# Will this change to a Trainium2 kernel pass its check?

The kernel runs 4 model parts in a row (aimv2, gmlpb, mamba370, rnnt) on the 8 cores of one Trainium2 chip. It is written with Tile and Bass and kept as a source tree under src/, which a build step joins into one file. The check builds it, runs it in the instruction-level simulator with the race detector on, and compares the outputs with a reference. The source before the change passes.

## The change

~~~diff
--- a/src/aimv2/dense.py
+++ b/src/aimv2/dense.py
@@ -60,7 +60,7 @@
         dense_in.gelu_first(k, counts, banks)
         for _ in range(2):
             turned = turn.copy(nc.vector, k.dve)
-        last = warm(k, k.bank[4], 9)
+        last = warm(k, k.bank[4], 14)
         finished(k, ["wposT", "bank0", "bank1"], turned, (k.pe, last))
         finished(k, "bank2", (k.act, done[2]), (k.pe, last))
 
--- a/src/mamba370/sequence.py
+++ b/src/mamba370/sequence.py
@@ -1,5 +1,5 @@
 from src.aimv2.down import down_rest
-from src.common.feed import Feed
+from src.common.feed import Feed, warm
 from src.common.section import behind, finished, section
 from src.mamba370 import link
 from src.mamba370.mix import Mix
@@ -30,27 +30,27 @@
         p.conv(0)
         got, copied = link.links(k, [(k.dve, p.u[3]), (k.act, mix.rows), *p.evac.values()], [k.bank[1], k.bank[2], k.bank[0]])
         p.conv(1)
+        k.dve.hold(nc.tensor, mix.columns)
+        p.gate(0, k.bank[7])
         mix.fade(1)
         mix.join(0)
-        k.dve.hold(nc.tensor, mix.columns)
-        vd = link.values(k, p.u[1], k.bank[7])
         k.dve.hold(nc.tensor, got)
         k.act.hold(nc.tensor, copied)
-        p.gate(0, k.bank[1])
+        vd = link.values(k, p.u[1], k.bank[1])
         mix.acc = k.bank[3:5]
-        k.dve.hold(nc.tensor, p.u[1])
         mix.product(0, vd)
         mix.spread(2)
+        mix.fade(2)
         mix.join(1)
-        mix.fade(2)
+        mix.product(1, vd)
+        mix.spread(3)
+        mix.fade(3)
         p.gate(1, k.bank[2])
         k.stream.release("wf", k.pe, k.pe.n)
-        mix.product(1, vd)
-        mix.spread(3)
         mix.join(2)
         first = mix.finish(0, nc.gpsimd, k.pool)
-        mix.fade(3)
         mix.product(2, vd)
+        warm(k, k.bank[0], 4)
         mix.join(3)
         mix.product(3, vd)
         end = mix.finish(1, nc.vector, k.dve)
--- a/src/rnnt/last.py
+++ b/src/rnnt/last.py
@@ -1,5 +1,5 @@
 from src.common.dims import LN_EXP, SIGMOID
-from src.common.feed import Feed
+from src.common.feed import Feed, warm
 from src.common.section import behind, finished, section
 from src.mamba370 import own
 from src.rnnt.drive import drive
@@ -30,6 +30,7 @@
         def between(i):
             if rest.take(2) < 2:
                 k.stream.issue("rdn1")
+                warm(k, k.bank[3], 4)
             if i == 6:
                 half.append(residual(k, 0, k.dve.n))
         def after(i):
--- a/src/rnnt/mlp.py
+++ b/src/rnnt/mlp.py
@@ -1,4 +1,5 @@
 from src.common.dims import ACT, ALU, BF16
+from src.common.feed import warm
 from src.common.norms import rstd
 from src.common.vectors import column
 from src.rnnt.loop import mm
@@ -27,6 +28,7 @@
     nc, pe, act, dve, st = k.nc, k.pe, k.act, k.dve, k["rstats"]
     rows = st[:, 0:4].rearrange("p (h s) -> p s h", s=2)
     mean, spread = st[:, 4:6], st[:, 6:8]
+    warm(k, k.bank[3], 3)
     dve.hold(nc.tensor)
     c = pe(nc.tensor.matmul(k.bank[1][:, 0:2], k["fold4"][:], rows[:, 0], start=True, stop=True))
     pe.hold(nc.vector, c)
@@ -38,6 +40,7 @@
     dve.hold(nc.vector)
     dve.hold(nc.tensor, dve(nc.vector.tensor_tensor(spread, spread, rows[:, 1], ALU.add)))
     c = pe(nc.tensor.matmul(k.bank[1][:, 0:2], k["fold4"][:], spread, start=True, stop=True))
+    warm(k, k.bank[3], 4)
     act.hold(nc.vector, rstd(k, st[:, 20:22], k.bank[1][:, 0:2], [(pe, c)]))
     for h in range(2):
         last = nc.vector.tensor_scalar(k["rhn"][:, h, :], k["x3"][:, h, :], st[:, 4 + h:5 + h], st[:, 20 + h:21 + h], ALU.subtract, ALU.mult)
~~~

## Review

The change reorders work in src/mamba370/sequence.py, adds warm calls on bank 0 there and on bank 3 in src/rnnt/last.py and src/rnnt/mlp.py, and raises the count of the warm on bank 4 in src/aimv2/dense.py from 9 to 14. The question is what order src/mamba370/sequence.py has before the change and which holds stand in it.

~~~text
$ cat -n src/mamba370/sequence.py | sed -n '1,80p'
1	from src.aimv2.down import down_rest
2	from src.common.feed import Feed
3	from src.common.section import behind, finished, section
4	from src.mamba370 import link
5	from src.mamba370.mix import Mix
6	from src.mamba370.project import Project, in_order
7	from src.mamba370.steps import running_sum, softplus, step_sizes
8	EXP = "exp_and_others"
9	def sequence(k):
10	    nc = k.nc
11	    with section(k, "mamba_sequence"):
12	        p = Project(k, k.bank[1:3], k.bank[3:5])
13	        for lane, c in in_order(k):
14	            lane.hold(nc.tensor, c)
15	        ready = step_sizes(k, k.bank[7])
16	        k.pe.hold(nc.sync)
17	        k.stream.issue("mwo10")
18	        nc.scalar.preload_act_table_set(EXP)
19	        p.tile(2, nc.vector, k.dve)
20	        ready = softplus(k, ready)
21	        p.tile(3, nc.scalar, k.act)
22	        p.tile(0, nc.vector, k.dve)
23	        mix = Mix(k, k.bank[5:7], running_sum(k, ready, k.bank[7], k.bank[0]))
24	        p.conv(2)
25	        p.tile(1, nc.scalar, k.act)
26	        mix.spread(0)
27	        p.conv(3)
28	        mix.fade(0)
29	        mix.spread(1)
30	        p.conv(0)
31	        got, copied = link.links(k, [(k.dve, p.u[3]), (k.act, mix.rows), *p.evac.values()], [k.bank[1], k.bank[2], k.bank[0]])
32	        p.conv(1)
33	        mix.fade(1)
34	        mix.join(0)
35	        k.dve.hold(nc.tensor, mix.columns)
36	        vd = link.values(k, p.u[1], k.bank[7])
37	        k.dve.hold(nc.tensor, got)
38	        k.act.hold(nc.tensor, copied)
39	        p.gate(0, k.bank[1])
40	        mix.acc = k.bank[3:5]
41	        k.dve.hold(nc.tensor, p.u[1])
42	        mix.product(0, vd)
43	        mix.spread(2)
44	        mix.join(1)
45	        mix.fade(2)
46	        p.gate(1, k.bank[2])
47	        k.stream.release("wf", k.pe, k.pe.n)
48	        mix.product(1, vd)
49	        mix.spread(3)
50	        mix.join(2)
51	        first = mix.finish(0, nc.gpsimd, k.pool)
52	        mix.fade(3)
53	        mix.product(2, vd)
54	        mix.join(3)
55	        mix.product(3, vd)
56	        end = mix.finish(1, nc.vector, k.dve)
57	        finished(k, "send5", (k.dve, end), (k.pool, first))
58	        behind(k)
59	        k.stream.issue("mwo11")
60	        Feed(down_rest(k, k.bank[0])).drain()
~~~

The old order gates through bank 1 after values on bank 7 and holds p.u[1] before product 0; the changed one swaps these banks and drops that hold. The question is what spread, fade, join, product and finish in src/mamba370/mix.py write, read and wait for.

~~~text
$ cat -n src/mamba370/mix.py | sed -n '1,80p'
1	from src.common.dims import A, AB, ACT, ALU, CORES, STEPS
2	from src.common.lanes import Ring
3	from src.mamba370.config import BEHIND, HEAD
4	class Mix:
5	    def __init__(self, k, banks, sums):
6	        self.k, self.ring, (self.rows, self.columns) = k, Ring(banks), sums
7	        self.scaled, self.read, self.exp, self.joined = {}, {}, {}, {}
8	    def spread(self, h):
9	        k, nc = self.k, self.k.nc
10	        bank = self.ring.take(nc.tensor)
11	        k.act.hold(nc.tensor, self.rows)
12	        c = k.pe(nc.tensor.matmul(bank[:], k["identf"][0:4, h:h + 1].to_broadcast([4, 128]), k["run"][:], start=True, stop=True))
13	        self.scaled[h] = (bank, c)
14	    def fade(self, h):
15	        k, nc, rc, i = self.k, self.k.nc, self.k["runc"], h % 2
16	        bank, c = self.scaled[h]
17	        k.pe.hold(nc.vector, c)
18	        k.dve.hold(nc.vector, self.columns)
19	        k.dve.hold(nc.scalar, self.columns)
20	        if h:
21	            k.act.hold(nc.vector, self.exp[h - 1][0])
22	        for a in range(4):
23	            last = nc.vector.tensor_scalar(k["dg"][:, a, :], bank[:, 128 * a:128 * a + 128], rc[:, a, h:h + 1], 0.0, ALU.add, ALU.min)
24	        n = k.dve(last)
25	        k.pe.hold(nc.scalar, c)
26	        k.dve.hold(nc.scalar, max(n, self.joined.get(h - 2, 0)))
27	        diag = k.act(nc.scalar.activation(k[f"fdd{i}"][:], k["dg"][:], ACT.Exp))
28	        for a, (lo, cols) in enumerate(BEHIND):
29	            last = nc.scalar.activation(k[f"fdo{i}"][:, lo:lo + cols], bank[:, 128 * a + 128:512], ACT.Exp, bias=rc[:, a, h:h + 1])
30	        self.exp[h] = (diag, k.act(last))
31	        self.ring.give((k.act, self.exp[h][1]))
32	    def join(self, h):
33	        k, nc, i = self.k, self.k.nc, h % 2
34	        k.act.hold(nc.vector, self.exp[h][1])
35	        if h > 1:
36	            k.pe.hold(nc.vector, self.read[h - 2])
37	        k.dve(nc.vector.tensor_tensor(k[f"ltd{i}"][:], k[f"fdd{i}"][:], k["gtd"][:], ALU.mult))
38	        self.joined[h] = k.dve(nc.vector.tensor_tensor(k[f"lto{i}"][:], k[f"fdo{i}"][:], k["gto"][:], ALU.mult))
39	    def product(self, h, ready):
40	        k, nc, i = self.k, self.k.nc, h % 2
41	        out = self.acc[h // 2][HEAD * i:HEAD * i + HEAD, :]
42	        k.dve.hold(nc.tensor, max(self.joined[h], ready))
43	        for a in range(4):
44	            last = nc.tensor.matmul(out[:, 128 * a:128 * a + 128], k["vd"][:, a, h, :], k[f"ltd{i}"][:, a, :], start=a == 0, stop=False, skip_group_check=True)
45	            if a < 3:
46	                lo, cols = BEHIND[a]
47	                last = nc.tensor.matmul(out[:, 128 * a + 128:512], k["vd"][:, a, h, :], k[f"lto{i}"][:, lo:lo + cols], start=False, stop=a == 2, skip_group_check=True)
48	        self.read[h] = k.pe(last)
49	    def finish(self, f, engine, lane):
50	        k, nc, mix, send, zs = self.k, self.k.nc, self.k["mix"], self.k["send5"], self.k["zs"]
51	        k.pe.hold(nc.vector, self.read[2 * f + 1])
52	        if f:
53	            k.pool.hold(nc.vector)
54	        c = k.dve(nc.vector.scalar_tensor_tensor(mix[:], k["u"][:, f, :], k["skip"][:, f:f + 1], self.acc[f][:], ALU.mult, ALU.add))
55	        k.dve.hold(engine, c)
56	        view = lambda t: t.rearrange("p (i c j) -> p c i j", i=STEPS, c=CORES)
57	        lane(engine.tensor_tensor(send[:, :, f, 0:A].rearrange("p c (i j) -> p c i j", i=STEPS), view(mix[:, 0:480]), view(zs[:, f, 0:480]), ALU.mult))
58	        view = lambda t: t.rearrange("p (c j) -> p c j", c=CORES)
59	        return lane(engine.tensor_tensor(send[:, :, f, A:AB], view(mix[:, 480:512]), view(zs[:, f, 480:512]), ALU.mult))
~~~

The sequence file showed the old order of holds; the body of gate is still unseen. The question is what tile, conv and gate in src/mamba370/project.py do with their banks, which engine sets p.u and p.evac, and which waits they issue.

~~~text
$ cat -n src/mamba370/project.py | sed -n '1,80p'
1	from src.common.dims import A, AB, ACT, ALU, CORES, STEPS
2	from src.common.lanes import Ring
3	from src.mamba370.config import VAL, Z
4	def in_order(k):
5	    nc, recv, hT = k.nc, k["recv4"], k["mhT"]
6	    k.pool(nc.gpsimd.memset(k["pre"][:, :, 0:4], 0.0))
7	    ready = []
8	    for t, (engine, lane) in enumerate(((nc.vector, k.dve), (nc.scalar, k.act), (nc.vector, k.dve), (nc.gpsimd, k.pool))):
9	        copy = engine.copy if engine is nc.scalar else engine.tensor_copy
10	        ready.append((lane, lane(copy(hT[:, t, 0:480].rearrange("p (i c j) -> p i c j", i=STEPS, c=CORES), recv[:, :, t, 0:A].rearrange("p c (i j) -> p i c j", i=STEPS)))))
11	    ready.append((k.dve, k.dve(nc.vector.tensor_copy(hT[:, :, 480:512].rearrange("p k (c j) -> p k c j", c=CORES), recv[:, :, :, A:AB].rearrange("p c k j -> p k c j")))))
12	    return ready
13	class Project:
14	    def __init__(self, k, banks, conv_banks):
15	        self.k, self.ring, self.conv_ring, self.evac, self.turned = k, Ring(banks), Ring(conv_banks), {}, 0
16	        self.u, self.last = {}, {}
17	    def dense(self, bank, lo, m):
18	        k = self.k
19	        for kt in range(4):
20	            last = k.nc.tensor.matmul(bank[0:m, :], k["wf"][:, kt, lo:lo + m], k["mhT"][:, kt, :], start=kt == 0, stop=kt == 3)
21	        return k.pe(last)
22	    def tile(self, f, engine, lane):
23	        k, bank = self.k, self.ring.take(self.k.nc.tensor)
24	        c = self.dense(bank, VAL + 128 * f, 128)
25	        k.pe.hold(engine, c)
26	        copy = engine.copy if engine is k.nc.scalar else engine.tensor_copy
27	        n = lane(copy(k["pre"][:, f, 4:516], bank[:]))
28	        self.ring.give((lane, n))
29	        self.evac[f] = (lane, n)
30	    def conv(self, f):
31	        k, nc, bank = self.k, self.k.nc, self.conv_ring.take(self.k.nc.tensor)
32	        lane, n = self.evac[f]
33	        lane.hold(nc.tensor, n)
34	        for j in range(4):
35	            last = nc.tensor.matmul(bank[:], k["dtap"][:, 4 * f + j, :], k["pre"][:, f, 1 + j:513 + j], start=j == 0, stop=j == 3)
36	        self.u[f] = self.silu(k["u"][:, f, :], bank, k.pe(last))
37	        self.conv_ring.give((k.dve, self.u[f]))
38	    def gate(self, f, bank):
39	        c = self.dense(bank, Z + 128 * f, 128)
40	        return self.silu(self.k["zs"][:, f, :], bank, c)
41	    def silu(self, out, bank, ready):
42	        k, th = self.k, self.k[f"th{self.turned % 2}"]
43	        k.pe.hold(k.nc.scalar, ready)
44	        k.dve.hold(k.nc.scalar, self.last.get(self.turned % 2, 0))
45	        c = k.act(k.nc.scalar.activation(th[:], bank[:], ACT.Tanh))
46	        k.act.hold(k.nc.vector, c)
47	        self.last[self.turned % 2] = n = k.dve(k.nc.vector.scalar_tensor_tensor(out, th[:], 1.0, bank[:], ALU.add, ALU.mult))
48	        self.turned += 1
49	        return n
~~~

The sequence file showed link.links and link.values taking banks; their bodies are still unseen. The question is which banks each writes, who copies them out, and what got and copied count in src/mamba370/link.py.

~~~text
$ cat -n src/mamba370/link.py | sed -n '1,80p'
1	from src.common.dims import ALU, BF16
2	from src.mamba370.config import BEHIND, T
3	def values(k, ready, bank):
4	    nc, pe, dve = k.nc, k.pe, k.dve
5	    dve.hold(nc.tensor, ready)
6	    ps = bank[:].bitcast(BF16)
7	    for r in range(4):
8	        for f in range(2):
9	            last = nc.tensor.transpose(ps[:, 256 * r + 128 * f:256 * r + 128 * f + 128], k["u"][:, f, 128 * r:128 * r + 128], k["ident"][:])
10	    pe.hold(nc.vector, pe(last))
11	    dve.hold(nc.vector)
12	    dt = k["dtc"][:].rearrange("p r h -> p (r h)").unsqueeze(2).to_broadcast([128, 16, 64])
13	    return dve(nc.vector.tensor_tensor(k["vd"][:].rearrange("p r h e -> p (r h) e"), ps.rearrange("p (g e) -> p g e", e=64), dt, ALU.mult))
14	def links(k, ready, banks):
15	    nc, pe, dve, act = k.nc, k.pe, k.dve, k.act
16	    for lane, c in ready:
17	        lane.hold(nc.tensor, c)
18	    places = ((banks[0], 0), (banks[1], 0), (banks[2], 0), (banks[1], 384))
19	    counts = {}
20	    for a in (0, 2, 1, 3):
21	        bank, at = places[a]
22	        t0 = 128 * a
23	        counts[a] = pe(nc.tensor.matmul(bank[:, at:at + T - t0], k["u"][:, 2, t0:t0 + 128], k["u"][:, 3, t0:T], start=True, stop=True))
24	    for a in (0, 2, 1, 3):
25	        bank, at = places[a]
26	        pe.hold(nc.vector, counts[3] if a == 1 else counts[a])
27	        last = dve(nc.vector.tensor_tensor(k["gtd"][:, a, :], bank[:, at:at + 128], k["causal"][:], ALU.mult))
28	    dve.hold(nc.scalar, last)
29	    for a in range(3):
30	        bank, at = places[a]
31	        lo, n = BEHIND[a]
32	        copied = act(nc.scalar.copy(k["gto"][:, lo:lo + n], bank[:, at + 128:at + 128 + n]))
33	    return last, copied
~~~

The sequence file showed Feed imported from src/common/feed.py, and the change imports warm from it too. The question is what warm writes, which operands it reads, and what it returns or waits for.

~~~text
$ cat -n src/common/feed.py | sed -n '1,80p'
1	class Feed:
2	    def __init__(self, *pieces):
3	        self.queue = list(pieces)
4	    def add(self, *pieces):
5	        self.queue += pieces
6	    def take(self, n=1):
7	        for i in range(n):
8	            while self.queue:
9	                try:
10	                    next(self.queue[0])
11	                    break
12	                except StopIteration:
13	                    self.queue.pop(0)
14	            else:
15	                return i
16	        return n
17	    def drain(self):
18	        while self.take():
19	            pass
20	def warm(k, bank, n, columns=512):
21	    for _ in range(n):
22	        last = k.nc.tensor.matmul(bank[:, 0:columns], k["ones"][:], k["ones"][:, 0:1].to_broadcast([128, columns]), start=True, stop=True)
23	    return k.pe(last)
~~~

Those files showed that product holds vd and joined on PE, link.values holds u[1], and warm holds no lane of its own before it writes a bank and counts once on k.pe. Open hazards: readers of banks 0 and 3 at each warm, bank 7 readers before gate, same-engine reads, lane counts. The question is how src/common/lanes.py counts, waits and rings.

~~~text
$ cat -n src/common/lanes.py | sed -n '1,80p'
1	class Lane:
2	    def __init__(self, tc, name):
3	        self.sem, self.n, self.seen = tc.alloc_semaphore(name), 0, {}
4	    def restart(self):
5	        self.n, self.seen = 0, {}
6	    def __call__(self, inst, by=1):
7	        inst.then_inc(self.sem, by)
8	        self.n += by
9	        return self.n
10	    def dma(self, inst):
11	        return self(inst, 16)
12	    def hold(self, engine, count=None):
13	        count = self.n if count is None else count
14	        if count > self.seen.get(engine.engine, 0):
15	            engine.wait_ge(self.sem, count)
16	            self.seen[engine.engine] = count
17	class Ring:
18	    def __init__(self, items):
19	        self.items, self.turn = list(items), -1
20	        self.credit = [None] * len(self.items)
21	    def restart(self):
22	        self.credit = [None] * len(self.items)
23	    def take(self, *engines):
24	        self.turn += 1
25	        credit = self.credit[self.turn % len(self.items)]
26	        for lane, count in credit or ():
27	            for engine in engines:
28	                lane.hold(engine, count)
29	        return self.items[self.turn % len(self.items)]
30	    def give(self, *credit, back=0):
31	        self.credit[(self.turn - back) % len(self.items)] = credit
~~~

Those files left open who reads bank 7 and bank 0 before gate 0 and before the warm on bank 0. The question is which engines read the banks in step_sizes, softplus and running_sum, and what rows and columns count in src/mamba370/steps.py.

~~~text
$ cat -n src/mamba370/steps.py | sed -n '1,80p'
1	from src.common.dims import ACT, ALU
2	from src.mamba370.config import DT, T
3	def wide(t):
4	    return t.unsqueeze(1).to_broadcast([128, 4, 4])
5	def step_sizes(k, bank):
6	    nc, pe, act, dve = k.nc, k.pe, k.act, k.dve
7	    xb, ab = k["xb"], k["ab"]
8	    for r in range(4):
9	        for kt in range(4):
10	            last = nc.tensor.matmul(bank[:, 4 * r:4 * r + 4], k["mhT"][:, kt, 128 * r:128 * r + 128], k["wf"][:, kt, DT:DT + 4], start=kt == 0, stop=kt == 3)
11	    pe.hold(nc.vector, pe(last))
12	    c = dve(nc.vector.tensor_tensor(xb[:], bank[:, 0:16].rearrange("p (r h) -> p r h", r=4), wide(k["hdt"][:, 0, :]), ALU.add))
13	    dve.hold(nc.scalar, c)
14	    for func, extra in ((ACT.Abs, {}), (ACT.Exp, {"scale": -1.0}), (ACT.Ln, {"bias": 1.0})):
15	        act.hold(nc.scalar)
16	        c = act(nc.scalar.activation(ab[:], (xb if func is ACT.Abs else ab)[:], func, **extra))
17	    return c
18	def softplus(k, ready):
19	    nc, dve = k.nc, k.dve
20	    xb, ab, da, dt = k["xb"], k["ab"], k["da"], k["dtc"]
21	    k.act.hold(nc.vector, ready)
22	    dve(nc.vector.scalar_tensor_tensor(dt[:], xb[:], 0.0, ab[:], ALU.max, ALU.add))
23	    dve.hold(nc.vector)
24	    return dve(nc.vector.scalar_tensor_tensor(da[:], dt[:], -1.0, wide(k["hf"][:]), ALU.mult, ALU.mult))
25	def running_sum(k, ready, bank, row_bank):
26	    nc, pe, act, dve = k.nc, k.pe, k.act, k.dve
27	    da, runp = k["da"][:].rearrange("p r h -> p (r h)"), k["runp"]
28	    dve.hold(nc.tensor, ready)
29	    nc.tensor.matmul(bank[:, 16:32], k["causalf"][:], da, start=True, stop=False, skip_group_check=True)
30	    for r in (3, 2, 1):
31	        last = nc.tensor.matmul(bank[:, 32 - 4 * r:32], k["onef"][:].to_broadcast([128, 128]), da[:, 0:4 * r], start=False, stop=r == 1, skip_group_check=True)
32	    pe.hold(nc.vector, pe(last))
33	    c = dve(nc.vector.tensor_copy(runp[:], bank[:, 16:32].rearrange("p (r h) -> p r h", r=4)))
34	    dve.hold(nc.tensor, c)
35	    for r in range(4):
36	        last = nc.tensor.transpose(row_bank[0:4, 128 * r:128 * r + 128], runp[:, r, :], k["identf"][:])
37	    pe.hold(nc.scalar, pe(last))
38	    rows = act(nc.scalar.copy(k["run"][:], row_bank[0:4, 0:T]))
39	    return rows, dve(nc.vector.tensor_scalar(k["runc"][:], bank[:, 16:32].rearrange("p (r h) -> p r h", r=4), -1.0, None, ALU.mult))
~~~

The feed file showed that warm holds no lane of its own, so bank 3 in src/rnnt/mlp.py must be free when it runs. The question is what surrounds the two warm calls there, and which banks and pieces of st they stand between.

~~~text
$ cat -n src/rnnt/mlp.py | sed -n '1,80p'
1	from src.common.dims import ACT, ALU, BF16
2	from src.common.norms import rstd
3	from src.common.vectors import column
4	from src.rnnt.loop import mm
5	HALF = 30
6	BANK = (7, 0)
7	def residual(k, h, ready):
8	    k.dve.hold(k.nc.tensor, ready)
9	    k.stream.ready(k.nc.tensor, "rwo")
10	    for kt in range(-1, 4):
11	        for j in range(4):
12	            out, cols = k.bank[BANK[h]][32 * j:32 * j + 32, 0:128], slice(128 * j, 128 * j + 128)
13	            if kt < 0:
14	                last = mm(k, out, k["ident"][0:64, HALF * h:HALF * h + 32], k["y2"][:, cols], True)
15	            else:
16	                last = mm(k, out, k["trC"][:, kt, HALF * h:HALF * h + 32], k["rwo"][:, kt, cols], False, kt == 3)
17	    return k.pe(last)
18	def statistics(k, h, count):
19	    nc, dve, x3, st = k.nc, k.dve, k["x3"], k["rstats"]
20	    k.pe.hold(nc.vector, count)
21	    dve(nc.vector.tensor_tensor(x3[:, h, :], k.bank[BANK[h]][:, 0:128], k["bo"][:], ALU.add))
22	    dve.hold(nc.vector)
23	    dve(nc.vector.bn_stats(st[:, 8 + 6 * h:14 + 6 * h], x3[:, h, :]))
24	    dve.hold(nc.vector)
25	    return dve(nc.vector.bn_aggr(st[:, 2 * h:2 * h + 2], st[:, 8 + 6 * h:14 + 6 * h]))
26	def norm(k):
27	    nc, pe, act, dve, st = k.nc, k.pe, k.act, k.dve, k["rstats"]
28	    rows = st[:, 0:4].rearrange("p (h s) -> p s h", s=2)
29	    mean, spread = st[:, 4:6], st[:, 6:8]
30	    dve.hold(nc.tensor)
31	    c = pe(nc.tensor.matmul(k.bank[1][:, 0:2], k["fold4"][:], rows[:, 0], start=True, stop=True))
32	    pe.hold(nc.vector, c)
33	    dve(nc.vector.tensor_copy(mean, k.bank[1][:, 0:2]))
34	    dve.hold(nc.vector)
35	    dve(nc.vector.tensor_tensor(spread, rows[:, 0], mean, ALU.subtract))
36	    dve.hold(nc.vector)
37	    dve(nc.vector.tensor_tensor(spread, spread, spread, ALU.mult))
38	    dve.hold(nc.vector)
39	    dve.hold(nc.tensor, dve(nc.vector.tensor_tensor(spread, spread, rows[:, 1], ALU.add)))
40	    c = pe(nc.tensor.matmul(k.bank[1][:, 0:2], k["fold4"][:], spread, start=True, stop=True))
41	    act.hold(nc.vector, rstd(k, st[:, 20:22], k.bank[1][:, 0:2], [(pe, c)]))
42	    for h in range(2):
43	        last = nc.vector.tensor_scalar(k["rhn"][:, h, :], k["x3"][:, h, :], st[:, 4 + h:5 + h], st[:, 20 + h:21 + h], ALU.subtract, ALU.mult)
44	    dve.hold(nc.tensor, dve(last))
45	    ps = k.bank[7][:].bitcast(BF16)
46	    for h in range(2):
47	        last = nc.tensor.transpose(ps[:, 128 * h:128 * h + 128], k["rhn"][:, h, :], k["ident"][:])
48	    pe.hold(nc.vector, pe(last))
49	    g, b = column(k, "rnnt_g_m", 4), column(k, "rnnt_b_m", 4)
50	    view = ps[:, 0:256].rearrange("p (h j t) -> p j h t", h=2, j=4)
51	    for j in range(4):
52	        last = nc.vector.tensor_scalar(k["rhT"][:, j], view[:, j], g[:, j:j + 1], b[:, j:j + 1], ALU.mult, ALU.add)
53	    return dve(last)
54	def up(k, ready):
55	    nc, pe, act, dve, bias = k.nc, k.pe, k.act, k.dve, column(k, "rnnt_b_mup", 16)
56	    dve.hold(nc.tensor, ready)
57	    k.stream.ready(nc.tensor, "rup0", "rup1", "rdn0", "rdn1")
58	    done = []
59	    for g in range(4):
60	        bank = k.bank[2 + g]
61	        for i in range(4):
62	            f = 4 * g + i
63	            for kt in range(4):
64	                last = nc.tensor.matmul(bank[:, 64 * i:64 * i + 64], k[f"rup{f // 8}"][:, kt, 128 * (f % 8):128 * (f % 8) + 128], k["rhT"][:, kt], start=kt == 0, stop=kt == 3)
65	        c = pe(last)
66	        out = k["rhid"][:, 4 * g:4 * g + 4, :]
67	        if g % 2:
68	            pe.hold(nc.vector, c)
69	            dve.hold(nc.vector)
70	            dve(nc.vector.tensor_tensor(k["rtmp"][:], bank[:, 0:256].rearrange("p (i t) -> p i t", i=4), bias[:, 4 * g:4 * g + 4].unsqueeze(2).to_broadcast([128, 4, 64]), ALU.add))
71	            dve.hold(nc.vector)
72	            done.append((dve, dve(nc.vector.tensor_scalar(out, k["rtmp"][:], 0.0, None, ALU.max))))
73	        else:
74	            pe.hold(nc.scalar, c)
75	            for i in range(4):
76	                last = nc.scalar.activation(out[:, i], bank[:, 64 * i:64 * i + 64], ACT.Relu, bias=bias[:, 4 * g + i:4 * g + i + 1])
77	            done.append((act, act(last)))
78	    return done
79	def down(k, done):
80	    nc, pe, dve, bank = k.nc, k.pe, k.dve, k.bank[6]
~~~

The feed file showed that take returns fewer than asked when the queue is empty, so the warm in between may run more than once. The question is which banks src/rnnt/last.py gives to drive, residual and the rest.

~~~text
$ cat -n src/rnnt/last.py | sed -n '1,80p'
1	from src.common.dims import LN_EXP, SIGMOID
2	from src.common.feed import Feed
3	from src.common.section import behind, finished, section
4	from src.mamba370 import own
5	from src.rnnt.drive import drive
6	from src.rnnt.loads import biases
7	from src.rnnt.loop import loop
8	from src.rnnt.mlp import mlp, residual, statistics
9	def last(k):
10	    nc = k.nc
11	    with section(k, "last"):
12	        rows = biases(k, k.io[2])
13	        padded = k.pool(nc.gpsimd.memset(k["trC"][:], 0.0))
14	        nc.scalar.preload_act_table_set(LN_EXP)
15	        gained, squared = own.gains_out(k)
16	        first = Feed(own.w_out(k, 0, gained, lambda: k.act.hold(nc.vector, scale), k.bank[0]))
17	        first.take(4)
18	        scale = own.sums(k, squared, k.bank[1])
19	        nc.scalar.preload_act_table_set(SIGMOID)
20	        first.drain()
21	        ready = k.dve.n
22	        k.io[2].hold(nc.tensor, rows)
23	        ready = drive(k, ready)
24	        k.io[2].hold(nc.vector, rows)
25	        k.pool.hold(nc.vector, padded)
26	        k.stream.issue("rup0")
27	        k.stream.issue("rdn0")
28	        half = []
29	        rest = Feed(own.w_out(k, 1, gained, lambda: None, k.bank[1]))
30	        def between(i):
31	            if rest.take(2) < 2:
32	                k.stream.issue("rdn1")
33	            if i == 6:
34	                half.append(residual(k, 0, k.dve.n))
35	        def after(i):
36	            if i == 7:
37	                statistics(k, 0, half[0])
38	        end = loop(k, ready, between, after)
39	        nc.scalar.preload_act_table_set(LN_EXP)
40	        end = mlp(k, end)
41	        finished(k, "y3", (k.dve, end))
42	        behind(k)
~~~

The question is which banks the loop in src/rnnt/loop.py uses, where it runs between, and whether bank 3 is written or read there while the added warm runs.

~~~text
$ cat -n src/rnnt/loop.py | sed -n '1,80p'
1	from src.common.dims import A, ACT, ALU, BF16, SEQ, STEPS
2	R, N, Z, TURN = 4, 5, 2, 6
3	BACK = ((R, 1), (N, 0), (Z, 2))
4	DRIVE = ((R, 0, 0), (N, 1, 128), (Z, 2, 0))
5	def mm(k, out, lhsT, rhs, start, stop=False):
6	    return k.nc.tensor.matmul(out, lhsT, rhs, start=start, stop=stop, skip_group_check=True)
7	def turn(k, slot, src, ready):
8	    nc, pe, dve = k.nc, k.pe, k.dve
9	    dve.hold(nc.tensor, ready)
10	    pt = k.bank[TURN][:].bitcast(BF16)
11	    pe.hold(nc.vector, pe(nc.tensor.transpose(pt[:, 0:128], src, k["ident"][:])))
12	    c = dve(nc.vector.tensor_copy(k["trT"][:, slot, :], pt[:, 0:128]))
13	    if slot:
14	        view = pt[:, 0:128].rearrange("p (g b) -> p g b", g=4)[:, :, 0:SEQ]
15	        dve(nc.vector.tensor_copy(k["trC"][:, :, SEQ * (slot - 1):SEQ * slot], view))
16	    return c
17	def drive_part(k, i, free):
18	    for (bank, gate, lo), (lane, c) in zip(DRIVE, free):
19	        lane.hold(k.nc.tensor, c)
20	        for g in range(4):
21	            mm(k, k.bank[bank][32 * g:32 * g + 32, lo:lo + 128], k["sel"][0:A, i, :], k["drive"][:, gate, 128 * g:128 * g + 128], True)
22	def loop(k, ready, between, after):
23	    nc, pe, act, dve = k.nc, k.pe, k.act, k.dve
24	    state = [k["state0"], k["state1"]]
25	    hb, rg, zg, ng, rn, rn2, zh, omz, nt = (k[n] for n in ("hb", "rg", "zg", "ng", "rn", "rn2", "zh", "omz", "nt"))
26	    first = dve(nc.vector.tensor_copy(state[0][:], k["h0"][:]))
27	    flipped = turn(k, 0, k["h0"][:], first)
28	    for lane, c in ready:
29	        lane.hold(nc.tensor, c)
30	    k.stream.ready(nc.tensor, "rback0", "rback1")
31	    drive_part(k, 0, [(dve, 0)] * 3)
32	    for i in range(STEPS):
33	        old, new = state[i % 2], state[1 - i % 2]
34	        dve.hold(nc.tensor, flipped)
35	        done = {}
36	        for bank, gate in BACK:
37	            for kt in range(4):
38	                for g in range(4):
39	                    w = k[f"rback{kt // 2}"][:, kt % 2, gate, 128 * g:128 * g + 128]
40	                    last = mm(k, k.bank[bank][32 * g:32 * g + 32, 0:128], k["trT"][:, i, 32 * kt:32 * kt + 32], w, False, kt == 3)
41	            done[bank] = pe(last)
42	        pe.hold(nc.scalar, done[R])
43	        r_read = act(nc.scalar.activation(rg[:], k.bank[R][:, 0:128], ACT.Sigmoid))
44	        pe.hold(nc.scalar, done[Z])
45	        z_read = act(nc.scalar.activation(zg[:], k.bank[Z][:, 0:128], ACT.Sigmoid))
46	        act.hold(nc.vector, r_read)
47	        pe.hold(nc.vector, done[N])
48	        dve(nc.vector.tensor_tensor(rn[:], rg[:], k.bank[N][:, 0:128], ALU.mult))
49	        dve.hold(nc.vector)
50	        n_read = dve(nc.vector.tensor_tensor(rn2[:], rn[:], k.bank[N][:, 128:256], ALU.add))
51	        if i + 1 < STEPS:
52	            drive_part(k, i + 1, [(act, r_read), (dve, n_read), (act, z_read)])
53	        dve.hold(nc.scalar, n_read)
54	        act.hold(nc.vector, z_read)
55	        act(nc.scalar.activation(ng[:], rn2[:], ACT.Tanh))
56	        dve(nc.vector.tensor_tensor(zh[:], zg[:], old[:], ALU.mult))
57	        dve(nc.vector.tensor_scalar(omz[:], zg[:], -1.0, 1.0, ALU.mult, ALU.add))
58	        act.hold(nc.vector)
59	        dve.hold(nc.vector)
60	        dve(nc.vector.tensor_tensor(nt[:], ng[:], omz[:], ALU.mult))
61	        dve.hold(nc.vector)
62	        c = dve(nc.vector.tensor_tensor(hb[:], nt[:], zh[:], ALU.add))
63	        dve(nc.vector.tensor_tensor(new[:], nt[:], zh[:], ALU.add))
64	        between(i)
65	        flipped = turn(k, i + 1, hb[:], c)
66	        after(i)
67	    for h in range(2):
68	        k.stream.release(f"rback{h}", pe, pe.n)
69	    return dve.n
~~~

The question is which banks drive in src/rnnt/drive.py writes, and which engine reads them with which count, before the loop starts.

~~~text
$ cat -n src/rnnt/drive.py | sed -n '1,60p'
1	from src.common.dims import A
2	from src.common.flips import flip, flip_out
3	def drive(k, ready):
4	    nc, pe, act, dve = k.nc, k.pe, k.act, k.dve
5	    xT, out = k["rxT"], k["drive"]
6	    dve.hold(nc.tensor, ready)
7	    view, c = flip(k, k.bank[7], k["y2"][0:A, 0:512], A, 4)
8	    dve.hold(nc.tensor, flip_out(k, xT[:], view, c))
9	    for i, gate in enumerate((0, 2, 1)):
10	        ps = k.bank[2 + i]
11	        k.stream.ready(nc.tensor, "rin0", "rin1")
12	        for kt in range(4):
13	            nc.tensor.matmul(ps[0:A, :], xT[:, kt, :], k[f"rin{kt // 2}"][:, kt % 2, gate, :], start=kt == 0, stop=False)
14	        c = pe(nc.tensor.matmul(ps[0:A, :], k["ones"][0:1, 0:A], k["rrow"][:, 512 * gate:512 * gate + 512], start=False, stop=True))
15	        if i == 1:
16	            pe.hold(nc.vector, c)
17	            dve(nc.vector.tensor_copy(out[:, i, :], ps[0:A, :]))
18	        else:
19	            pe.hold(nc.scalar, c)
20	            act(nc.scalar.copy(out[:, i, :], ps[0:A, :]))
21	    for h in range(2):
22	        k.stream.release(f"rin{h}", pe, c)
23	    return [(dve, dve.n), (act, act.n)]
~~~

The loop and drive lines show bank 3 free in the loop. The sequence lines showed down_rest on bank 0 after the added warm. The question is which engine reads bank 0 in src/aimv2/down.py, and under which count.

~~~text
$ cat -n src/aimv2/down.py | sed -n '1,40p'
1	from src.common.dims import ABC, ALU, D
2	from src.common.section import finished
3	def down_first(k, n, bank, between=1):
4	    nc, pe, dve = k.nc, k.pe, k.dve
5	    for f in range(22):
6	        k.stream.ready(nc.tensor, f"down{n}{f // 8}")
7	        last = nc.tensor.matmul(bank[0:ABC, :], k["hid"][:, f, 0:ABC], k[f"down{n}{f // 8}"][:, f % 8, :], start=f == 0, stop=f == 21)
8	        if f == 21:
9	            c = pe(last)
10	            for j in range(3):
11	                k.stream.release(f"down{n}{j}", pe, c, last=False)
12	            pe.hold(nc.vector, c)
13	            cols = slice(512 * n, 512 * n + 512)
14	            c = dve(nc.vector.tensor_tensor(k["y0_0"][:, cols], bank[0:ABC, :], k["x1_0"][:, cols], ALU.add))
15	            finished(k, "y0_0", (dve, c))
16	        if f % between == between - 1:
17	            yield c if f == 21 else None
18	def down_rest(k, bank):
19	    nc, pe, dve = k.nc, k.pe, k.dve
20	    for f in range(22):
21	        for n in range(2):
22	            k.stream.ready(nc.tensor, f"down{n}{f // 8}")
23	            last = nc.tensor.matmul(bank[D * n:D * n + D, :], k["hid"][:, f, ABC:ABC + D], k[f"down{n}{f // 8}"][:, f % 8, :], start=f == 0, stop=f == 21)
24	        if f == 21:
25	            c = pe(last)
26	            for n in range(2):
27	                for j in range(3):
28	                    k.stream.release(f"down{n}{j}", pe, c)
29	            pe.hold(nc.vector, c)
30	            finished(k, "y0_1", (dve, dve(nc.vector.tensor_tensor(k["y0_1"][:], bank[:], k["x1_1"][:], ALU.add))))
31	        if f % 2:
32	            yield
~~~

The question for the check is whether the reordered kernel passes.

## Verdict

1. The change moves gate 0 to bank 7 and values to bank 1, moves spread, fade and product earlier, and adds warm matmuls.
2. Bank 7: its last DVE read is runc, steps.py line 39; the hold on mix.columns now stands before gate 0.
3. Bank 1: links is read by DVE and ACT; the holds on got and copied precede values. The removed hold on u[1] is repeated in link.py line 5, before product 0 writes bank 3.
4. fade(2) overwrites fdd0 and fdo0 after joined[0]; fade(3) overwrites fdd1 and fdo1 after joined[1], since join(1) still precedes it (mix.py line 26). join(2) and join(3) hold read[0] and read[1]. Ring takes and gives still pair.
5. th0 and th1 keep their holds in silu.
6. The warm on bank 0 follows the holds on rows and copied; down_rest restarts that bank on PE.
7. Bank 3 in rnnt: drive's DVE reader is covered by the hold at loop.py line 9, in turn called from line 27 with a later dve count; loop uses 4, 5, 2 and 6, residual 7 and 0, and up restarts bank 3. Bank 4 in dense was warmed before.
8. Counts are captured by value. Heaviest risk: the fade and join order, closed by step 4.

Forecast: passes.

## The check

~~~text
tile_stack_aimv2_gmlpb_mamba370_rnnt.py: 51 modules, 1916 lines
Relative error of output 0 in the simulator: 3.386e-03
Relative error of output 1 in the simulator: 5.304e-03
Relative error of output 2 in the simulator: 7.124e-03
Relative error of output 3 in the simulator: 8.391e-03
1 passed
~~~

## What the pass rests on

The check passed with relative errors from 3.386e-03 to 8.391e-03. Line 26 of mix.py waits for joined[h - 2] when fade is emitted. The question is in which order lines 40 to 58 of the changed sequence.py now emit join 1, spread 3 and fade 3.

~~~text
$ cat -n src/mamba370/sequence.py | sed -n '28,60p'
28	        mix.fade(0)
29	        mix.spread(1)
30	        p.conv(0)
31	        got, copied = link.links(k, [(k.dve, p.u[3]), (k.act, mix.rows), *p.evac.values()], [k.bank[1], k.bank[2], k.bank[0]])
32	        p.conv(1)
33	        k.dve.hold(nc.tensor, mix.columns)
34	        p.gate(0, k.bank[7])
35	        mix.fade(1)
36	        mix.join(0)
37	        k.dve.hold(nc.tensor, got)
38	        k.act.hold(nc.tensor, copied)
39	        vd = link.values(k, p.u[1], k.bank[1])
40	        mix.acc = k.bank[3:5]
41	        mix.product(0, vd)
42	        mix.spread(2)
43	        mix.fade(2)
44	        mix.join(1)
45	        mix.product(1, vd)
46	        mix.spread(3)
47	        mix.fade(3)
48	        p.gate(1, k.bank[2])
49	        k.stream.release("wf", k.pe, k.pe.n)
50	        mix.join(2)
51	        first = mix.finish(0, nc.gpsimd, k.pool)
52	        mix.product(2, vd)
53	        warm(k, k.bank[0], 4)
54	        mix.join(3)
55	        mix.product(3, vd)
56	        end = mix.finish(1, nc.vector, k.dve)
57	        finished(k, "send5", (k.dve, end), (k.pool, first))
58	        behind(k)
59	        k.stream.issue("mwo11")
60	        Feed(down_rest(k, k.bank[0])).drain()
~~~

Those lines show join 1 at line 44, ahead of fade 3 at line 47, so joined[1] exists when fade 3 asks for it. The question is whether the kernel fails when spread 3 and fade 3 are emitted before join 1, all else kept.

The change pulls fade ahead, and its safety rests on join(1) standing before fade(3). The DVE reads fdd1 and fdo1 in join(1); ACT overwrites both in fade(3), after waiting for DVE at the count n of its dg writes, which covers join(1) if that was emitted earlier. With fade(3) first, joined.get(1, 0) is 0 and n precedes join(1), while the hold of join(1) on exp[1] of ACT is already covered by the one on exp[2] in fade(3). Nothing then orders the overwrite with the read, so the race detector should report a data race on fdd1 or fdo1 between ACT and DVE.

~~~diff
--- a/src/mamba370/sequence.py
+++ b/src/mamba370/sequence.py
@@ -41,10 +41,10 @@
         mix.product(0, vd)
         mix.spread(2)
         mix.fade(2)
+        mix.spread(3)
+        mix.fade(3)
         mix.join(1)
         mix.product(1, vd)
-        mix.spread(3)
-        mix.fade(3)
         p.gate(1, k.bank[2])
         k.stream.release("wf", k.pe, k.pe.n)
         mix.join(2)
~~~

The build should succeed and the simulator's race detector should raise RaceCondition on fdd1 or fdo1, between an ACT activation at mix.py line 27 or 29 and a DVE tensor_tensor at line 37 or 38.

~~~text
tile_stack_aimv2_gmlpb_mamba370_rnnt.py: 51 modules, 1916 lines
E   concourse.bass_interp.WorkerRaceCondition: Worker process crashed during simulation: 1 (exit code 1), 2 (exit code 1), 3 (exit code 1), 4 (exit code 1), 5 (exit code 1), 6 (exit code 1), 7 (exit code 1), 8 (exit code 1)
E   Worker 1 raised bass_rust.RaceCondition: Single-core race (core 0)
E   WRITE(timed_kernel/fdd1_2537) without proper synchronization with prior op READ(timed_kernel/fdd1_2537) which is DVE instruction #220, but this WRITE is only synchronized with DVE instructions through #219.
E   Prior Instruction I-2598 : DVE TensorTensor out=[dt.bfloat16@timed_kernel/ltd1_2597_set:[[512, 128], [1, 512]]] in=[dt.bfloat16@timed_kernel/fdd1_2537_set:[[512, 128], [1, 512]], dt.bfloat16@timed_kernel/gtd_2503_set:[[512, 128], [1, 512]]] op=AluOpType.mult  update:S[dve]++1 layer=timed_kernel
E   Current Instruction I-2593 : ACT Activation wait:S[dve]>=147 out=[dt.bfloat16@timed_kernel/fdd1_2537_set:[[512, 128], [1, 512]]] in=[dt.float32@timed_kernel/dg_2474_set:[[512, 128], [1, 512]], 0, 1, 0] func=ActivationFunctionType.Exp  update:S[act]++1 layer=timed_kernel
E   Prior READ AP: PhysicalAccessPattern(ap=[[512, 128], [1, 512]], offset=0, dtype=dt.bfloat16, dynamic_ap_info=None, memref='timed_kernel/fdd1_2537', memsetref='timed_kernel/fdd1_2537_set', shape_register=None, bass_ap=None)
E   Current WRITE AP: PhysicalAccessPattern(ap=[[512, 128], [1, 512]], offset=0, dtype=dt.bfloat16, dynamic_ap_info=None, memref='timed_kernel/fdd1_2537', memsetref='timed_kernel/fdd1_2537_set', shape_register=None, bass_ap=None)
E   Shadow view of prior READ:1830
E   Shadow view of current WRITE:1830
E   Prior Instruction Traceback:
E     File "test_sim_stack_aimv2_gmlpb_mamba370_rnnt.py", line 1161, in test_tile_stack_aimv2_gmlpb_mamba370_rnnt
E       _rtest()
E     File "test_sim_stack_aimv2_gmlpb_mamba370_rnnt.py", line 867, in test_tile_stack_aimv2_gmlpb_mamba370_rnnt
E       _ret = tile_stack_aimv2_gmlpb_mamba370_rnnt_kernel(tc, ins, outs)
E     File "src/main.py:26, in tile_stack_aimv2_gmlpb_mamba370_rnnt_kernel
E       schedule__run(k)
E     File "src/schedule.py:39, in schedule__run
E       mamba370_sequence__sequence(k)
E     File "src/mamba370/sequence.py:46, in mamba370_sequence__sequence
E       mix.join(1)
E     File "src/mamba370/mix.py:37, in join
E       k.dve(nc.vector.tensor_tensor(k[f"ltd{i}"][:], k[f"fdd{i}"][:], k["gtd"][:], common_dims__ALU.mult))
E   Current Instruction Traceback:
E     File "test_sim_stack_aimv2_gmlpb_mamba370_rnnt.py", line 1161, in test_tile_stack_aimv2_gmlpb_mamba370_rnnt
E       _rtest()
E     File "test_sim_stack_aimv2_gmlpb_mamba370_rnnt.py", line 867, in test_tile_stack_aimv2_gmlpb_mamba370_rnnt
E       _ret = tile_stack_aimv2_gmlpb_mamba370_rnnt_kernel(tc, ins, outs)
E     File "src/main.py:26, in tile_stack_aimv2_gmlpb_mamba370_rnnt_kernel
E       schedule__run(k)
E     File "src/schedule.py:39, in schedule__run
E       mamba370_sequence__sequence(k)
E     File "src/mamba370/sequence.py:45, in mamba370_sequence__sequence
E       mix.fade(3)
E     File "src/mamba370/mix.py:27, in fade
E       diag = k.act(nc.scalar.activation(k[f"fdd{i}"][:], k["dg"][:], common_dims__ACT.Exp))
E   caused by RuntimeError: in instruction I-2593: OpDebugInfo(OpDebugInfoData { op_name: None, tensorizer_id: None, filename: Some("tile_stack_aimv2_gmlpb_mamba370_rnnt.py"), lineno: Some(1308), bass_funcname: Some("mamba370_mix__Mix.fade"), kernel_name: Some("test_tile_stack_aimv2_gmlpb_mamba370_rnnt:timed_kernel"), 
E   (The other workers' errors are in this exception's `raised`, and on stderr.)
1 failed
~~~

## Why

In src/mamba370/mix.py, `join(1)` on DVE reads `fdd1` and `fdo1`, and `fade(3)` on ACT overwrites both. In the version that passed, src/mamba370/sequence.py emits `join(1)` before `fade(3)`, so the count of semaphore `dve` that `fade(3)` waits for at line 26 of mix.py covers those reads. With `spread(3)` and `fade(3)` emitted first, ACT waited for `dve` at 147, which reached DVE instruction #219, while the read of `fdd1` in `join(1)` was #220, and worker 1 raised RaceCondition on `fdd1`. This run bears out the order of `join(1)` and `fade(3)` alone; the runs do not isolate the exchange of banks 7 and 1 or the added `warm` calls.

In these runs the kernel held with `join(1)` emitted before `fade(3)`, as in the source before the change, and failed with `fade(3)` emitted first.

Read before the verdict: src/mamba370/sequence.py:1-80, src/mamba370/mix.py:1-80, src/mamba370/project.py:1-80, src/mamba370/link.py:1-80, src/common/feed.py:1-80, src/common/lanes.py:1-80, src/mamba370/steps.py:1-80, src/rnnt/mlp.py:1-80, src/rnnt/last.py:1-80, src/rnnt/loop.py:1-80, src/rnnt/drive.py:1-60, src/aimv2/down.py:1-40.
